# Will this change to a Trainium2 kernel pass its check?

The kernel runs 3 model parts in a row (w2v, aftf, olmo1) on the 8 cores of one Trainium2 chip. It is written with Tile and Bass and kept as a source tree under src/, which a build step joins into one file. The check builds it, runs it in the instruction-level simulator with the race detector on, and compares the outputs with a reference. The source before the change passes.

## The change

~~~diff
--- a/src/aftf/groups.py
+++ b/src/aftf/groups.py
@@ -1,8 +1,11 @@
 from types import SimpleNamespace
 from src.aftf.config import BA, BM, BUP, EPS, GA, GM, MINE
-ENTER = SimpleNamespace(T=MINE, z="zg2", h="x1_s", vec="vec2", gain=GA, bias=BA, bank=0)
-GROUP = SimpleNamespace(
-    T=MINE, mix="mix2_d", w="wo2", x="xC", z="zg2", h="h2_s", scratch="stg2", row=1, vec="vec2", gain=GM, bias=BM, eps=EPS, after="bd2", bank=0,
-    hd="h2_d", wup="wup2", hid="hid2", bup=BUP, wdn="wdn2", ps="p2_s", pd="p2_d", y="y2", all="y2_all",
-)
+ENTER = SimpleNamespace(T=MINE, at=0, z="zg2", h="x1_s", vec="vec2", gain=GA, bias=BA, bank=0)
+PROJECT = SimpleNamespace(T=MINE, mix="mix2_d", w="wo2", x="xC", z="zg2", scratch="stg2", row=1, eps=EPS, after="bd2", bank=0)
+def stripe(h):
+    return SimpleNamespace(
+        T=32, at=32 * h, z="zg2", h=f"h2_s{h}", vec="vec2", gain=GM, bias=BM, bank=2 * h, hd=f"h2_d{h}", wup="wup2", hid=f"hid2_{h}", bup=BUP,
+        wdn="wdn2", ps=f"p2_{h}_s", pd=f"p2_{h}_d", x="xC", y="y2",
+    )
+STRIPES = (stripe(0), stripe(1))
 
--- a/src/aftf/plan.py
+++ b/src/aftf/plan.py
@@ -20,13 +20,13 @@
     "mix2_s": (119 * KB, (128, 8, 64), BF16, 10, 12),
     "mix2_d": (120 * KB, (128, 8, 64), BF16, 10, 12),
     "xC": (110 * KB, (64, 1024), F32, 8, 15),
-    "zg2": (116 * KB, (64, 1024), BF16, 8, 15),
-    "h2_s": (124 * KB + 512, (128, 8, 64), BF16, 12, 14),
-    "h2_d": (127 * KB, (128, 8, 512), BF16, 12, 14),
-    "hid2": (155 * KB, (128, 4, 512), BF16, 14, 14),
-    "p2_s": (165 * KB, (128, 8, 512), BF16, 14, 15),
-    "p2_d": (173 * KB, (128, 8, 512), BF16, 14, 15),
-    "y2": (193 * KB, (64, 1024), BF16, 15, 17),
+    "zg2": (205 * KB, (64, 1024), BF16, 8, 15),
+    **{f"h2_s{h}": (124 * KB + 512 + 512 * h, (128, 8, 32), BF16, 12, 14) for h in range(2)},
+    **{f"h2_d{h}": ((127 + 4 * h) * KB, (128, 8, 256), BF16, 10, 14) for h in range(2)},
+    **{f"hid2_{h}": ((155 + 2 * h) * KB, (128, 4, 256), BF16, 14, 14) for h in range(2)},
+    **{f"p2_{h}_s{j}": ((165 + 4 * h + 2 * j) * KB, (128, 8, 128), BF16, 14, 15) for h in range(2) for j in range(2)},
+    **{f"p2_{h}_d{j}": ((173 + 4 * h + 2 * j) * KB, (128, 8, 128), BF16, 10, 15) for h in range(2) for j in range(2)},
+    "y2": (42 * KB, (64, 1024), BF16, 15, 17),
     "bo2": (199 * KB, (64, 1024), BF16, 5, 8),
     "bd2": (201 * KB, (64, 1024), BF16, 5, 15),
     "vec2": (197 * KB + 160, (128, 40), F32, 0, 15),
--- a/src/common/arena.py
+++ b/src/common/arena.py
@@ -1,5 +1,5 @@
 from src.common.types import BF16, F32
-SIZE = 205 * 1024
+SIZE = 207 * 1024
 PAIRS = 4
 def width(shape, dtype):
     n = 4 if dtype == F32 else 2
--- a/src/common/finish.py
+++ b/src/common/finish.py
@@ -2,16 +2,16 @@
 from src.common.types import ALU
 def run(K, p):
     nc, a, T = K.nc, K.A, p.T
-    pd, x, y = a[p.pd], a[p.x], a[p.y]
+    x, y, rows = a[p.x], a[p.y], slice(p.at, p.at + T)
     with section(K, "finish_" + p.y) as s:
         for half in range(2):
             ps, cols = a.bank(p.bank + half), slice(512 * half, 512 * half + 512)
+            pd = a[f"{p.pd}{half}"]
             for j in range(4):
                 for r in range(8):
-                    c = T * (4 * half + j)
-                    mm = nc.tensor.matmul(ps[0:T, 128 * j : 128 * j + 128], lhsT=pd[:, r, c : c + T], rhs=a["ident"][:, :], start=r == 0, stop=r == 7)
+                    mm = nc.tensor.matmul(ps[rows, 128 * j : 128 * j + 128], lhsT=pd[:, r, T * j : T * j + T], rhs=a["ident"][:, :], start=r == 0, stop=r == 7)
             s.dve.wait(s.pe.tick(mm))
-            s.dve.tick(nc.vector.tensor_tensor(out=y[:, cols], in0=x[:, cols], in1=ps[0:T, :], op=ALU.add))
-        s.last(s.pe, pd, a["ident"])
+            s.dve.tick(nc.vector.tensor_tensor(out=y[rows, cols], in0=x[rows, cols], in1=ps[rows, :], op=ALU.add))
+            s.last(s.pe, pd, a["ident"])
         s.last(s.dve, x, y, a.pair[p.bank // 2])
 
--- a/src/common/mlp.py
+++ b/src/common/mlp.py
@@ -24,11 +24,13 @@
                 mm = nc.tensor.matmul(ps, lhsT=w[:, k, 128 * j : 128 * j + 128], rhs=cols, start=k == 0, stop=k == 7)
             s.act.wait(s.pe.tick(mm))
             b, out = a[p.vec][:, p.bup + j : p.bup + j + 1], hid[:, j, r0 * T : r0 * T + nr * T]
+            s.last(s.pe, h, w)
+            s.last(s.act, hid, a[p.vec], a.pair[3])
             banks.give(s.act.tick(nc.scalar.activation(out=out, in_=ps, func=ACTF.Gelu_apprx_tanh, bias=b)))
             yield
 def down(K, s, p, banks, tiles):
     nc, a, T = K.nc, K.A, p.T
-    w, hid, out = a[p.wdn], a[p.hid], a[p.ps]
+    w, hid = a[p.wdn], a[p.hid]
     s.pe.wait(*banks.emptied[-1:])
     for j in tiles:
         for r0, nr in chunks(T):
@@ -37,22 +39,21 @@
                 mm = nc.tensor.matmul(ps, lhsT=w[:, k, 128 * j : 128 * j + 128], rhs=hid[:, k, r0 * T : r0 * T + nr * T], start=k == 0, stop=k == 3)
             e, copy = ((s.dve, nc.vector.tensor_copy), (s.act, nc.scalar.copy))[banks.i % 2]
             e.wait(s.pe.tick(mm))
-            banks.give(e.tick(copy(out[:, r0 : r0 + nr, T * j : T * j + T], ps.rearrange("p (s t) -> p s t", t=T))))
+            out = a[f"{p.ps}{j // 4}"]
+            s.last(s.pe, w, hid)
+            s.last(e, out, a.pair[3])
+            banks.give(e.tick(copy(out[:, r0 : r0 + nr, T * (j % 4) : T * (j % 4) + T], ps.rearrange("p (s t) -> p s t", t=T))))
             yield
 def run(K, p, ups=(), downs=(), beside=None, loads=()):
     a = K.A
     with section(K, f"mlp_{p.hid}_{len(ups)}{len(downs)}") as s:
-        banks, other = Banks(K, s), beside and beside(K, s)
-        for n, steps in ((2, up(K, s, p, banks, ups)), (1, down(K, s, p, banks, downs))):
-            for i, _ in enumerate(steps):
+        banks = Banks(K, s)
+        if beside:
+            beside.into(s)
+        for other, steps in ((None, up(K, s, p, banks, ups)), (beside, down(K, s, p, banks, downs))):
+            for _ in steps:
                 if banks.i == 1:
                     K.stream.put(K, s, loads, (s.pe, 1))
-                for _ in range(n if other else 0):
+                if other:
                     other.step()
-        if other:
-            other.close()
-        s.last(s.pe, *([a[p.hd], a[p.wup]] if ups else []), *([a[p.wdn]] if downs else []), a[p.hid])
-        s.last(s.act, a[p.hid], *([a[p.vec]] if ups else []), a.pair[3], *([a[p.ps]] if downs else []))
-        if downs:
-            s.last(s.dve, a[p.ps], a.pair[3])
 
--- a/src/common/project.py
+++ b/src/common/project.py
@@ -26,8 +26,8 @@
     z, h, vec, ps = a[p.z], a[p.h], a[p.vec], a.half(p.bank + 2)
     with section(K, "columns_" + p.h) as s:
         for k in range(8):
-            x = z[0:T, :].rearrange("p (f k) -> p f k", k=8)[:, :, k]
-            step = nc.tensor.transpose(ps[:, T * k : T * k + T], x, a["ident"][0:T, 0:T])
+            x = z[p.at : p.at + T, :].rearrange("p (f k) -> p f k", k=8)[:, :, k]
+            step = nc.tensor.transpose(ps[:, T * k : T * k + T], x, a["ident"][p.at : p.at + T, p.at : p.at + T])
         s.dve.wait(s.pe.tick(step))
         for k in range(8):
             s1, s2 = vec[:, p.gain + k : p.gain + k + 1], vec[:, p.bias + k : p.bias + k + 1]
--- a/src/common/section.py
+++ b/src/common/section.py
@@ -3,30 +3,31 @@
 def whole(t):
     return t[tuple(slice(None) for _ in t.shape)]
 class Clock:
-    def __init__(self, engine, sem):
-        self.engine, self.sem, self.n, self.seen = engine, sem, 0, {}
+    def __init__(self, section, engine, sem):
+        self.section, self.engine, self.sem, self.n, self.seen = section, engine, sem, 0, {}
     def tick(self, step):
         step.then_inc(self.sem, 1)
         self.n += 1
         return self, self.n
     def wait(self, *marks):
         for clock, n in marks:
-            if self.seen.get(clock, 0) < n:
+            if clock.section is self.section and self.seen.get(clock, 0) < n:
                 self.seen[clock] = n
                 self.engine.wait_ge(clock.sem, n)
 class Section:
     def __init__(self, nc, sems, done):
-        self.done, self.at_end, self.loads = done, [], {}
-        self.sp = Clock(nc.sync, None)
-        self.clocks = [Clock(getattr(nc, e), s) for e, s in zip(ENGINES, sems)]
+        self.done, self.at_end, self.loads = done, {}, {}
+        self.sp = Clock(self, nc.sync, None)
+        self.clocks = [Clock(self, getattr(nc, e), sem) for e, sem in zip(ENGINES, sems)]
         self.pe, self.act, self.dve, self.pool = self.clocks
     def free(self, mark, *tensors):
         self.done.setdefault((mark[0].sem, mark[1]), []).extend(map(whole, tensors))
     def last(self, clock, *tensors):
-        self.at_end.append((clock, tensors))
+        for t in tensors:
+            self.at_end[clock, t.name] = t
     def close(self):
-        for clock, tensors in self.at_end:
-            self.free((clock, clock.n), *tensors)
+        for (clock, _), t in self.at_end.items():
+            self.free((clock, clock.n), t)
         for c in self.clocks:
             if c.n:
                 self.done.setdefault((c.sem, c.n), [])
--- a/src/olmo1/plan.py
+++ b/src/olmo1/plan.py
@@ -7,16 +7,16 @@
     **{f"upw{i}": (GATE_AT[i] * KB + 8 * KB, (128, 2, 8, 256), BF16, (8, 9, 12, 13)[i], 16) for i in range(4)},
     **{f"dn{i}": (DOWN_AT[i] * KB, (128, 8, 2, 256), BF16, (15, 15, 14, 14)[i], 17) for i in range(4)},
     "z3_s": (67 * KB, (128, 16, 32), BF16, 15, 16),
-    "z3_d": (135 * KB, (128, 8, 512), BF16, 15, 16),
-    "sel": (42 * KB, (32, 224), BF16, 14, 17),
-    "sel_f": (43 * KB, (32, 224), F32, 14, 14),
+    "z3_d": (135 * KB, (128, 8, 512), BF16, 11, 16),
+    "sel": (44 * KB, (32, 224), BF16, 14, 17),
+    "sel_f": (45 * KB, (32, 224), F32, 14, 14),
     "res3": (20 * KB, (32, 8, 256), BF16, 16, 17),
     **{f"hid3_s{q}": ((173 + q) * KB, (128, 2, 256), BF16, 16, 17) for q in range(4)},
     **{f"hid3_d{q}": ((102 + 8 * q) * KB, (128, 8, 512), BF16, 16, 17) for q in range(4)},
     "sg0": (178 * KB, (128, 256), F32, 16, 16),
     "sg1": (179 * KB, (128, 256), F32, 16, 16),
     "y3": (177 * KB, (128, 2, 256), BF16, 17, 17),
-    "y2c": (151 * KB, (32, 8, 256), BF16, 15, 17),
+    "y2c": (16 * KB, (32, 8, 256), BF16, 15, 17),
     "vec3": (197 * KB + 320, (128, 16), F32, 0, 15),
     "vec3_b": (197 * KB + 384, (128, 16), BF16, 0, 5),
 }
--- a/src/schedule.py
+++ b/src/schedule.py
@@ -22,11 +22,12 @@
             stages(K)
 def stages(K):
     a, load_ = K.A, K.stream.issue
-    A, B, C = GROUP["A"], GROUP["B"], aftf_groups.GROUP
+    A, B, (C, D) = GROUP["A"], GROUP["B"], aftf_groups.STRIPES
     load_(K, "first", load.first(K))
     load.vectors(K)
+    load.biases(K)
     consts.make(K)
-    with exchange.round_of(K, 8, "h0_d0", "h0_d1", "mixA_d", "mixB_d", "hA_d", "hB_d", "pA_d", "x1_d"):
+    with exchange.round_of(K, 9, "h0_d0", "h0_d1", "mixA_d", "mixB_d", "hA_d", "hB_d", "pA_d0", "pA_d1", "x1_d"):
         w2v_enter.run(K, 0)
         load.cast(K)
         for b in range(2):
@@ -34,59 +35,76 @@
             gather_rows(K, f"h0_d{b}", f"h0_s{b}")
             if b == 0:
                 w2v_enter.run(K, 1)
+        load.residual(K)
         qkv.run(K, 0)
         qkv.run(K, 1, load.second(K) + aftf_load.early(K))
-        load.biases(K)
-        load.residual(K)
-        attend.run(K, w2v.A, (0, 1))
+        both = attend.Attend(K, (w2v.A, w2v.B))
+        attend.steps(K, both, 12)
         scatter(K, "mixA_d", "mixA_s")
         aftf_load.vectors(K)
         olmo1_load.vectors(K)
         aftf_load.biases(K)
+        attend.steps(K, both, 3)
         project.run(K, A)
+        attend.steps(K, both, 2)
         project.columns(K, A)
         gather_rows(K, "hA_d", "hA_s")
-        mlp.run(K, A, range(4), range(8), beside=lambda K, s: attend.Attend(K, s, w2v.B, (0, 1)))
-        scatter(K, "pA_d", "pA_s")
+        attend.steps(K, both, 4)
+        mlp.run(K, A, range(4))
+        mlp.run(K, A, downs=range(4), beside=both)
+        scatter(K, "pA_d0", "pA_s0")
+        mlp.run(K, A, downs=range(4, 8))
+        scatter(K, "pA_d1", "pA_s1")
         scatter(K, "mixB_d", "mixB_s")
         near.run(K)
+        finish.run(K, A)
+        enter.run(K, a["yA"])
+        load_(K, "olmo1_0", olmo1_load.gate_up(K, 0))
         project.run(K, B)
-        finish.run(K, A)
-        load_(K, "aftf_late", aftf_load.late(K) + olmo1_load.gate_up(K, 0))
-        enter.run(K, a["yA"])
+        project.columns(K, aftf_groups.ENTER)
+        gather_rows(K, "x1_d", "x1_s")
         project.columns(K, B)
         gather_rows(K, "hB_d", "hB_s")
-        project.columns(K, aftf_groups.ENTER)
-        gather_rows(K, "x1_d", "x1_s")
+        load_(K, "aftf_late", aftf_load.late(K))
+    mix.run(K)
     mlp.run(K, B, range(4), loads=olmo1_load.gate_up(K, 1))
-    with exchange.round_of(K, 5, "y0_root", "mix2_d", "h2_d", "p2_d", "pB_d"):
-        mix.run(K)
+    with exchange.round_of(K, 11, "y0_root", "mix2_d", "h2_d0", "h2_d1", "p2_0_d0", "p2_0_d1", "p2_1_d0", "p2_1_d1", "pB_d0", "pB_d1", "z3_d"):
         scatter(K, "mix2_d", "mix2_s")
-        stores.send_stripes(K, a["y0_root"], w2v.A.stripes, a["yA"])
-        mlp.run(K, B, downs=(0, 1, 2, 3, 4))
-        project.run(K, C)
-        mlp.run(K, B, downs=(5, 6))
-        project.columns(K, C)
-        gather_rows(K, "h2_d", "h2_s")
-        mlp.run(K, B, downs=(7,))
-        scatter(K, "pB_d", "pB_s")
-        mlp.run(K, C, range(4), range(8), loads=olmo1_load.gate_up(K, 2) + olmo1_load.gate_up(K, 3))
-        scatter(K, "p2_d", "p2_s")
-    with exchange.round_of(K, 3, "y0_root", "y1_root", "z3_d"):
-        finish.run(K, B)
-        load_(K, "olmo1_4", olmo1_load.down(K, 0) + olmo1_load.down(K, 1) + olmo1_load.down(K, 2) + olmo1_load.down(K, 3))
+        mlp.run(K, B, downs=(0, 1, 2, 3))
+        project.run(K, aftf_groups.PROJECT)
+        mlp.run(K, B, downs=(4, 5))
+        for p in (C, D):
+            project.columns(K, p)
+            gather_rows(K, p.hd, p.h)
+        mlp.run(K, B, downs=(6, 7))
+        mlp.run(K, C, range(4), range(4), loads=olmo1_load.gate_up(K, 2) + olmo1_load.gate_up(K, 3))
+        scatter(K, "p2_0_d0", "p2_0_s0")
+        mlp.run(K, C, downs=range(4, 8))
+        scatter(K, "p2_0_d1", "p2_0_s1")
+        mlp.run(K, D, range(4))
         finish.run(K, C)
         olmo1_enter.run(K, a["y2"])
+        mlp.run(K, D, downs=range(2))
         olmo1_enter.columns(K)
         exchange.gather(K, a["z3_d"][:, :, :], a["z3_s"][:, :, :].rearrange("p c t -> p (c t)"))
-        stores.send_stripes(K, a["y0_root"], w2v.B.stripes, a["yB"])
-        stores.send_stripes(K, a["y1_root"], ((0, 1), (256, 1)), a["y2"])
-    down.selector(K)
-    with exchange.round_of(K, 6, "res3", "hid3_d0", "hid3_d1", "hid3_d2", "hid3_d3", "y2_root"):
+        scatter(K, "pB_d0", "pB_s0")
+        scatter(K, "pB_d1", "pB_s1")
+        mlp.run(K, D, downs=range(2, 8))
+        scatter(K, "p2_1_d0", "p2_1_s0")
+        scatter(K, "p2_1_d1", "p2_1_s1")
+        stores.send_stripes(K, a["y0_root"], w2v.A.stripes, a["yA"])
+        finish.run(K, B)
+        finish.run(K, D)
+    with exchange.round_of(K, 8, "y0_root", "y1_root", "res3", "hid3_d0", "hid3_d1", "hid3_d2", "hid3_d3", "y2_root"):
         scatter(K, "res3", "y2c")
+        down.selector(K)
+        load_(K, "olmo1_4", olmo1_load.down(K, 0) + olmo1_load.down(K, 1) + olmo1_load.down(K, 2) + olmo1_load.down(K, 3))
         for q in range(4):
             gateup.quarter(K, q)
             exchange.gather(K, a[f"hid3_d{q}"][:, :, :], a[f"hid3_s{q}"][:, :, :].rearrange("p j t -> p (j t)"))
+            if q == 0:
+                stores.send_stripes(K, a["y0_root"], w2v.B.stripes, a["yB"])
+                stores.send_stripes(K, a["y1_root"], ((0, 1), (256, 1)), a["y2"])
         stores.store(K, 0, a["y0_root"])
         stores.store(K, 1, a["y1_root"])
         down.run(K)
--- a/src/w2v/attend.py
+++ b/src/w2v/attend.py
@@ -3,7 +3,7 @@
 from src.w2v.config import BLOCK
 def units(g, b):
     q0, n = g.spans[b]
-    return [(b, e, q0 + 128 * i, 128 * i) for i in range(n // 128) for e in range(2)] + [(b, None, q0 + n - 64, n - 64)]
+    return [(g, b, e, q0 + 128 * i, 128 * i) for i in range(n // 128) for e in range(2)] + [(g, b, None, q0 + n - 64, n - 64)]
 def pieces(g, b):
     q, end = g.spans[b][0], sum(g.spans[b])
     while q < end:
@@ -11,84 +11,89 @@
         yield q - g.spans[b][0], q // 256, q % 256 // 32, (stop - q) // 32
         q = stop
 class Attend:
-    def __init__(self, K, s, g, blocks):
-        self.K, self.s, self.g, self.blocks, self.i = K, s, g, blocks, 0
-        self.todo = [u for b in blocks for u in units(g, b)]
-        self.ends = {sum(u[0] <= b for u in self.todo): b for b in blocks}
+    def __init__(self, K, groups):
+        self.K, self.s, self.i = K, None, 0
+        self.todo = [u for g in groups for b in range(2) for u in units(g, b)]
         self.exps, self.scaled, self.flipped, self.copied, self.mixed = [], [], [], [], []
+    def into(self, s):
+        self.s = s
+        return self
+    def ends(self, i):
+        return 0 <= i < len(self.todo) and (i + 1 == len(self.todo) or self.todo[i + 1][:2] != self.todo[i][:2])
     def step(self):
-        K, s, g, i, n, copied = self.K, self.s, self.g, self.i, len(self.todo), self.copied
+        K, s, i, n = self.K, self.s, self.i, len(self.todo)
         if i < n:
-            self.exps.append(weigh(K, s, g, self.todo[i], i, self.exps[i - 2 : i - 1], self.flipped[i - 4 : i - 3]))
+            self.exps.append(weigh(K, s, self.todo[i], i, self.exps[-2:-1], self.flipped[i - 4 : i - 3]))
         if 0 <= i - 1 < n:
             self.scaled.append(scale(K, s, i - 1, self.exps[i - 1]))
         if 0 <= i - 4 < n:
-            copied.append(copy(K, s, self.todo[i - 4], i - 4, self.flipped[i - 4]))
+            self.copied.append(copy(K, s, self.todo[i - 4], i - 4, self.flipped[i - 4]))
         if 0 <= i - 3 < n:
-            self.flipped.append(flip(K, s, i - 3, self.scaled[i - 3], copied[-1:]))
-        if i - 4 in self.ends:
-            self.mixed.append(mix(K, s, g, self.ends[i - 4], copied[i - 6 : i - 4], self.mixed[-1:]))
+            self.flipped.append(flip(K, s, i - 3, self.scaled[i - 3], self.copied[-1:]))
+        if self.ends(i - 4):
+            self.mixed.append(mix(K, s, *self.todo[i - 4][:2], self.copied[-2:], self.mixed[-1:]))
         self.i += 1
-        return self.i < n + 5
-    def close(self):
-        while self.step():
-            pass
-        s, g, a, blocks = self.s, self.g, self.K.A, self.blocks
-        s.last(s.pe, a["q" + g.name], a["kT"], a["v"], a["ident"], *(a[f"p{i}"] for i in range(4)), *(a[f"pT{2 * b + e}"] for b in blocks for e in range(2)))
-        s.last(s.dve, a[f"mix{g.name}_s"], a["att1"], a.pair[2])
-        s.last(s.act, a.pair[0], a.pair[1], a.pair[2])
-def weigh(K, s, g, unit, i, pair_free, p_free):
+def weigh(K, s, unit, i, pair_free, p_free):
     nc, a = K.nc, K.A
-    b, e, q0, _ = unit
-    q, kT, ps, p, st = a["q" + g.name], a["kT"], a.pair[i % 2], a[f"p{i % 4}"], a["att1"][:, i, :]
+    g, b, e, q0, _ = unit
+    q, kT, pair, p, att = a["q" + g.name], a["kT"], a.pair[i % 2], a[f"p{i % 4}"], a["att1"]
+    st = att[:, i, :]
     s.pe.wait(*pair_free)
     for half in range(2):
         c = BLOCK * b + 320 * half
         for e1 in (0, 1) if e is None else (e,):
             rows = slice(64 * e1, 64 * e1 + 64)
-            out, cols = (ps[rows, half, 0:320], slice(q0, q0 + 64)) if e is None else (ps[:, half, 0:320], slice(q0, q0 + 128))
+            out, cols = (pair[rows, half, 0:320], slice(q0, q0 + 64)) if e is None else (pair[:, half, 0:320], slice(q0, q0 + 128))
             step = nc.tensor.matmul(out, lhsT=q[rows, cols], rhs=kT[rows, c : c + 320], start=True, stop=True)
     s.dve.wait(s.pe.tick(step))
-    top = s.dve.tick(nc.vector.tensor_reduce(out=st[:, 0:1], in_=ps[:, :, 0:320], axis=AX.XY, op=ALU.max, negate=True))
+    top = s.dve.tick(nc.vector.tensor_reduce(out=st[:, 0:1], in_=pair[:, :, 0:320], axis=AX.XY, op=ALU.max, negate=True))
     s.act.wait(top, *p_free)
     out = p[:, :].rearrange("p (h c) -> p h c", h=2)
-    return s.act.tick(nc.scalar.activation(out=out, in_=ps[:, :, 0:320], func=ACTF.Exp, bias=st[:, 0:1], scale=1.0, accum_out=st[:, 1:2]))
+    s.last(s.pe, q, kT)
+    s.last(s.act, pair, att, p)
+    return s.act.tick(nc.scalar.activation(out=out, in_=pair[:, :, 0:320], func=ACTF.Exp, bias=st[:, 0:1], scale=1.0, accum_out=st[:, 1:2]))
 def scale(K, s, i, ready):
-    nc, p, st = K.nc, K.A[f"p{i % 4}"], K.A["att1"][:, i, :]
+    nc, p, att = K.nc, K.A[f"p{i % 4}"], K.A["att1"]
+    st = att[:, i, :]
     s.dve.wait(ready)
     s.dve.wait(s.dve.tick(nc.vector.reciprocal(st[:, 2:3], st[:, 1:2])))
+    s.last(s.dve, p, att)
     return s.dve.tick(nc.vector.tensor_scalar(out=p[:, :], in0=p[:, :], scalar1=st[:, 2:3], scalar2=None, op0=ALU.mult))
 def flip(K, s, i, ready, bank_free):
     nc, p, ps = K.nc, K.A[f"p{i % 4}"], K.A.half(4)
     s.pe.wait(ready, *bank_free)
     for r in range(5):
         step = nc.tensor.transpose(ps[:, 128 * r : 128 * r + 128], p[:, 128 * r : 128 * r + 128], K.A["ident"][:, :])
+    s.last(s.pe, p, K.A["ident"], K.A.pair[2])
     return s.pe.tick(step)
 def copy(K, s, unit, i, ready):
     nc, a = K.nc, K.A
-    b, e, _, c = unit
+    _, b, e, _, c = unit
     cols = a.half(4)[:, 0:640].rearrange("p (r t) -> p r t", r=5)
     clock, put = (s.dve, nc.vector.tensor_copy) if i % 4 == 3 else (s.act, nc.scalar.copy)
     clock.wait(ready)
-    if e is None:
-        put(a[f"pT{2 * b}"][:, :, c : c + 64], cols[:, :, 0:64])
-        return clock.tick(put(a[f"pT{2 * b + 1}"][:, :, c : c + 64], cols[:, :, 64:128]))
-    return clock.tick(put(a[f"pT{2 * b + e}"][:, :, c : c + 128], cols))
+    for e1 in (0, 1) if e is None else (e,):
+        pT, n = a[f"pT{2 * b + e1}"], 64 if e is None else 128
+        step = put(pT[:, :, c : c + n], cols[:, :, 64 * e1 : 64 * e1 + 64] if e is None else cols)
+        s.last(clock, pT, a.pair[2])
+    return clock.tick(step)
 def mix(K, s, g, b, ready, bank_free):
     nc, a, n = K.nc, K.A, g.spans[b][1]
-    out = a.bank(5)[:, 0:n]
+    out, mixed = a.bank(5)[:, 0:n], a[f"mix{g.name}_s"]
     s.pe.wait(*ready, *bank_free)
     for r in range(5):
         for e in range(2):
-            rows = slice(64 * e, 64 * e + 64)
-            step = nc.tensor.matmul(out[rows, :], lhsT=a["v"][:, 5 * b + r, rows], rhs=a[f"pT{2 * b + e}"][:, r, 0:n], start=r == 0, stop=r == 4)
+            rows, pT = slice(64 * e, 64 * e + 64), a[f"pT{2 * b + e}"]
+            step = nc.tensor.matmul(out[rows, :], lhsT=a["v"][:, 5 * b + r, rows], rhs=pT[:, r, 0:n], start=r == 0, stop=r == 4)
+            s.last(s.pe, pT, a["v"])
     s.dve.wait(s.pe.tick(step))
     for c, h, s0, ns in pieces(g, b):
-        dst = a[f"mix{g.name}_s"][:, s0 : s0 + ns, 32 * h : 32 * h + 32]
-        src = out[:, c : c + 32 * ns].rearrange("p (s i) -> p s i", i=32)
-        step = nc.vector.tensor_copy(dst, src)
+        step = nc.vector.tensor_copy(mixed[:, s0 : s0 + ns, 32 * h : 32 * h + 32], out[:, c : c + 32 * ns].rearrange("p (s i) -> p s i", i=32))
+    s.last(s.dve, mixed, a.pair[2])
     return s.dve.tick(step)
-def run(K, g, blocks):
-    with section(K, f"attend{g.name}{blocks[0]}") as s:
-        Attend(K, s, g, blocks).close()
+def steps(K, attend, n):
+    with section(K, f"attend{attend.i}") as s:
+        attend.into(s)
+        for _ in range(n):
+            attend.step()
 
--- a/src/w2v/enter.py
+++ b/src/w2v/enter.py
@@ -3,7 +3,7 @@
 from src.common.section import section
 from src.w2v.config import EPS
 from src.w2v.load import BA, GA
-COLUMNS = [SimpleNamespace(T=80, z=f"xe{b}", h=f"h0_s{b}", vec="vec1", gain=GA, bias=BA, bank=2 * b) for b in range(2)]
+COLUMNS = [SimpleNamespace(T=80, at=0, z=f"xe{b}", h=f"h0_s{b}", vec="vec1", gain=GA, bias=BA, bank=2 * b) for b in range(2)]
 def run(K, b):
     nc, a = K.nc, K.A
     x, sc = a[f"xe{b}"], a["st1"][0:80, b, :]
--- a/src/w2v/groups.py
+++ b/src/w2v/groups.py
@@ -5,7 +5,7 @@
     n = g.name
     return SimpleNamespace(
         T=g.mine, mix=f"mix{n}_d", w="wo1", x="x" + n, z="zg", h=f"h{n}_s", scratch="stg1", row="AB".index(n), vec="vec1", gain=GM, bias=BM, eps=EPS,
-        after="bd1", bank=bank, hd=f"h{n}_d", wup="wup1", hid="hid" + n, bup=BUP, wdn="wdn1", ps=f"p{n}_s", pd=f"p{n}_d", y="y" + n, all=f"y{n}_all",
+        after="bd1", bank=bank, hd=f"h{n}_d", wup="wup1", hid="hid" + n, bup=BUP, wdn="wdn1", ps=f"p{n}_s", pd=f"p{n}_d", y="y" + n, at=0,
     )
 GROUP = {"A": names(A, 0), "B": names(B, 0)}
 
--- a/src/w2v/load.py
+++ b/src/w2v/load.py
@@ -9,14 +9,13 @@
         t = K.A[f"xe{b}"]
         out.append((t, t[0:64, :], x[bass.ds(K.rank * 64 + 640 * b, 64), :]))
         out.append((t, t[64:80, :], x[bass.ds(K.rank * 16 + 640 * b + 512, 16), :]))
-    return out + [folded(K, f"w{n}1", "w2v_w_" + n) for n in "kqv"]
-def second(K):
-    rest = []
     for g in (A, B):
         t = K.A[f"x{g.name}b"]
         for h, (start, step) in enumerate(g.stripes):
-            rest.append((t, t[32 * h : 32 * h + 32, :], rows(K.ins["w2v_x"], start, step, K.rank * 32, 32)))
-    return rest + [blocked(K, "wo1", "w2v_w_o"), folded(K, "wup1", "w2v_w_up"), blocked(K, "wdn1", "w2v_w_down")]
+            out.append((t, t[32 * h : 32 * h + 32, :], rows(x, start, step, K.rank * 32, 32)))
+    return out + [folded(K, f"w{n}1", "w2v_w_" + n) for n in "vkq"]
+def second(K):
+    return [blocked(K, "wo1", "w2v_w_o"), folded(K, "wup1", "w2v_w_up"), blocked(K, "wdn1", "w2v_w_down")]
 def vectors(K):
     nc, i, s = K.nc, K.ins, K.A["vec1_b"]
     for name, c, n in (("g_a", GA, 8), ("b_a", BA, 8), ("b_q", BQ, 1), ("b_k", BK, 1), ("b_v", BV, 1), ("g_m", GM, 8), ("b_m", BM, 8)):
@@ -31,5 +30,5 @@
 def residual(K):
     for g in (A, B):
         x = K.A["x" + g.name]
-        K.nc.gpsimd.tensor_tensor(out=x[:, :], in0=K.A[f"x{g.name}b"][:, :], in1=K.A["bo1"][0 : g.mine, :], op=ALU.add)
+        K.nc.vector.tensor_tensor(out=x[:, :], in0=K.A[f"x{g.name}b"][:, :], in1=K.A["bo1"][0 : g.mine, :], op=ALU.add)
 
--- a/src/w2v/plan.py
+++ b/src/w2v/plan.py
@@ -34,10 +34,10 @@
     "hB_d": (143 * KB, (128, 8, 768), BF16, 0, 9),
     "hidA": (155 * KB, (128, 4, 512), BF16, 6, 6),
     "hidB": (159 * KB, (128, 4, 768), BF16, 9, 11),
-    "pA_s": (165 * KB, (128, 8, 512), BF16, 6, 8),
-    "pA_d": (173 * KB, (128, 8, 512), BF16, 0, 8),
-    "pB_s": (181 * KB, (128, 8, 768), BF16, 11, 13),
-    "pB_d": (143 * KB, (128, 8, 768), BF16, 11, 13),
+    **{f"pA_s{h}": (165 * KB + 4096 * h, (128, 8, 256), BF16, 6, 8) for h in range(2)},
+    **{f"pA_d{h}": (173 * KB + 4096 * h, (128, 8, 256), BF16, 0, 8) for h in range(2)},
+    **{f"pB_s{h}": (181 * KB + 6144 * h, (128, 8, 384), BF16, 11, 13) for h in range(2)},
+    **{f"pB_d{h}": (143 * KB + 6144 * h, (128, 8, 384), BF16, 11, 13) for h in range(2)},
     "yA": (193 * KB, (64, 1024), BF16, 8, 10),
     "yB": (195 * KB, (96, 1024), BF16, 13, 14),
     "vec1_b": (199 * KB, (128, 40), BF16, 0, 0),
~~~

## Review

The diff moves tiles in several plan tables, splits others, moves biases, residual and w2v loads, and reorders src/schedule.py. Which files make up src/, and where are the tile tables, the loads and the exchange rounds kept?

~~~text
$ wc -l src/*
    1 src/NAME
    3 src/aftf/config.py
   14 src/aftf/enter.py
    7 src/aftf/groups.py
   22 src/aftf/load.py
   57 src/aftf/mix.py
   24 src/aftf/near.py
   37 src/aftf/plan.py
  206 src/build.py
   28 src/common/arena.py
   15 src/common/consts.py
   21 src/common/context.py
   37 src/common/exchange.py
   16 src/common/finish.py
   57 src/common/mlp.py
   16 src/common/norms.py
   37 src/common/project.py
   39 src/common/section.py
   11 src/common/stores.py
   26 src/common/stream.py
    5 src/common/types.py
    6 src/main.py
    2 src/olmo1/config.py
   26 src/olmo1/down.py
   31 src/olmo1/enter.py
   22 src/olmo1/gateup.py
   15 src/olmo1/load.py
   22 src/olmo1/plan.py
   98 src/schedule.py
    8 src/shards.py
   93 src/w2v/attend.py
   22 src/w2v/config.py
   15 src/w2v/enter.py
   10 src/w2v/groups.py
   34 src/w2v/load.py
   51 src/w2v/plan.py
   45 src/w2v/qkv.py
 1179 total
~~~

The listing shows src/w2v/load.py with 34 lines, and the diff moves the xAb and xBb loads there and residual from gpsimd to vector. Which engine writes bo1, and does anything in this file put a wait between biases and residual?

~~~text
$ cat -n src/w2v/load.py | sed -n '1,34p'
1	from concourse import bass
2	from src.common.stream import blocked, folded
3	from src.common.types import ALU
4	from src.w2v.config import A, B, rows
5	GA, BA, BQ, BK, BV, GM, BM, BUP = 0, 8, 16, 17, 18, 19, 27, 35
6	def first(K):
7	    x, out = K.ins["w2v_x"], []
8	    for b in range(2):
9	        t = K.A[f"xe{b}"]
10	        out.append((t, t[0:64, :], x[bass.ds(K.rank * 64 + 640 * b, 64), :]))
11	        out.append((t, t[64:80, :], x[bass.ds(K.rank * 16 + 640 * b + 512, 16), :]))
12	    return out + [folded(K, f"w{n}1", "w2v_w_" + n) for n in "kqv"]
13	def second(K):
14	    rest = []
15	    for g in (A, B):
16	        t = K.A[f"x{g.name}b"]
17	        for h, (start, step) in enumerate(g.stripes):
18	            rest.append((t, t[32 * h : 32 * h + 32, :], rows(K.ins["w2v_x"], start, step, K.rank * 32, 32)))
19	    return rest + [blocked(K, "wo1", "w2v_w_o"), folded(K, "wup1", "w2v_w_up"), blocked(K, "wdn1", "w2v_w_down")]
20	def vectors(K):
21	    nc, i, s = K.nc, K.ins, K.A["vec1_b"]
22	    for name, c, n in (("g_a", GA, 8), ("b_a", BA, 8), ("b_q", BQ, 1), ("b_k", BK, 1), ("b_v", BV, 1), ("g_m", GM, 8), ("b_m", BM, 8)):
23	        nc.scalar.dma_start(out=s[:, c : c + n], in_=i["w2v_" + name][:].rearrange("(p k) -> p k", k=n))
24	    nc.scalar.dma_start(out=s[:, BUP : BUP + 4], in_=i["w2v_b_up"][:].rearrange("(j p) -> p j", p=128), allow_slow_non_contiguous=True)
25	def cast(K):
26	    K.nc.gpsimd.tensor_copy(K.A["vec1"][:, 0:39], K.A["vec1_b"][:, 0:39])
27	def biases(K):
28	    nc, i, a = K.nc, K.ins, K.A
29	    nc.scalar.dma_start(out=a["bo1"][:, :], in_=i["w2v_b_o"][:].unsqueeze(0).broadcast_to([96, 1024]))
30	    nc.scalar.dma_start(out=a["bd1"][:, :], in_=i["w2v_b_down"][:].unsqueeze(0).broadcast_to([96, 1024]))
31	def residual(K):
32	    for g in (A, B):
33	        x = K.A["x" + g.name]
34	        K.nc.gpsimd.tensor_tensor(out=x[:, :], in0=K.A[f"x{g.name}b"][:, :], in1=K.A["bo1"][0 : g.mine, :], op=ALU.add)
~~~

The listing shows src/w2v/plan.py with 51 lines, and the diff edits its pA, pB tables. Which byte ranges and stages do xAb, xBb, bo1, the weights and the gathered tiles hold?

~~~text
$ cat -n src/w2v/plan.py | sed -n '1,51p'
1	from src.common.types import BF16, F32
2	KB = 1024
3	PLAN = {
4	    **{f"xe{b}": ((155 + 2 * b) * KB, (80, 1024), BF16, 0, 0) for b in range(2)},
5	    **{f"h0_s{b}": (159 * KB + 1280 * b, (128, 8, 80), BF16, 0, 1) for b in range(2)},
6	    **{f"h0_d{b}": (10 * KB * b, (128, 8, 640), BF16, 0, 1) for b in range(2)},
7	    "wq1": (121 * KB, (128, 8, 128), BF16, 0, 1),
8	    "wk1": (123 * KB, (128, 8, 128), BF16, 0, 1),
9	    "wv1": (125 * KB, (128, 8, 128), BF16, 0, 1),
10	    "vT": (190 * KB, (128, 640), BF16, 1, 1),
11	    "qA": (46 * KB, (128, 512), BF16, 1, 6),
12	    "qB": (47 * KB, (128, 768), BF16, 1, 6),
13	    "kT": (48 * KB + 512, (128, 1280), BF16, 1, 6),
14	    "v": (51 * KB, (128, 10, 128), BF16, 1, 6),
15	    "p0": (54 * KB, (128, 640), BF16, 2, 6),
16	    "p1": (54 * KB + 1280, (128, 640), BF16, 2, 6),
17	    "p2": (54 * KB + 2560, (128, 640), BF16, 2, 6),
18	    "p3": (54 * KB + 3840, (128, 640), BF16, 2, 6),
19	    **{f"pT{i}": ((0, 181)[i // 2] * KB + 4480 * (i % 2), (128, 5, 448), BF16, 2, 6) for i in range(4)},
20	    "wo1": (70 * KB, (128, 8, 1024), BF16, 0, 7),
21	    "wup1": (86 * KB, (128, 8, 512), BF16, 0, 9),
22	    "wdn1": (94 * KB, (128, 4, 1024), BF16, 0, 11),
23	    "xA": (102 * KB, (64, 1024), F32, 0, 8),
24	    "xB": (106 * KB, (96, 1024), F32, 0, 13),
25	    "xAb": (110 * KB, (64, 1024), BF16, 0, 1),
26	    "xBb": (112 * KB, (96, 1024), BF16, 0, 1),
27	    "mixA_s": (114 * KB, (128, 8, 64), BF16, 2, 4),
28	    "mixA_d": (115 * KB, (128, 8, 64), BF16, 0, 4),
29	    "mixB_s": (116 * KB, (128, 8, 96), BF16, 3, 7),
30	    "mixB_d": (117 * KB + 512, (128, 8, 96), BF16, 0, 7),
31	    "hA_s": (121 * KB, (128, 8, 64), BF16, 4, 6),
32	    "hB_s": (122 * KB, (128, 8, 96), BF16, 7, 9),
33	    "hA_d": (127 * KB, (128, 8, 512), BF16, 0, 6),
34	    "hB_d": (143 * KB, (128, 8, 768), BF16, 0, 9),
35	    "hidA": (155 * KB, (128, 4, 512), BF16, 6, 6),
36	    "hidB": (159 * KB, (128, 4, 768), BF16, 9, 11),
37	    "pA_s": (165 * KB, (128, 8, 512), BF16, 6, 8),
38	    "pA_d": (173 * KB, (128, 8, 512), BF16, 0, 8),
39	    "pB_s": (181 * KB, (128, 8, 768), BF16, 11, 13),
40	    "pB_d": (143 * KB, (128, 8, 768), BF16, 11, 13),
41	    "yA": (193 * KB, (64, 1024), BF16, 8, 10),
42	    "yB": (195 * KB, (96, 1024), BF16, 13, 14),
43	    "vec1_b": (199 * KB, (128, 40), BF16, 0, 0),
44	    "vec1": (197 * KB, (128, 40), F32, 0, 13),
45	    "bo1": (66 * KB, (96, 1024), BF16, 0, 1),
46	    "bd1": (68 * KB, (96, 1024), BF16, 0, 13),
47	    "st1": (62 * KB + 512, (128, 2, 16), F32, 0, 1),
48	    "stg1": (197 * KB + 768, (128, 2, 16), F32, 4, 13),
49	    "att1": (63 * KB, (128, 20, 4), F32, 2, 6),
50	    "zg": (64 * KB, (96, 1024), BF16, 4, 7),
51	}
~~~

Both bias and residual lines are raw instructions: bo1 is written by a scalar DMA at line 29 and residual at line 34 reads it and xAb. In the plan bo1 and xAb have stages 0 to 1, and xA 102 KB starts below xAb 110 KB. pT0 to pT3 and att1 serve both groups. How does a section order itself against the work outside and against other sections?

~~~text
$ cat -n src/common/section.py | sed -n '1,39p'
1	from contextlib import contextmanager
2	ENGINES = ("tensor", "scalar", "vector", "gpsimd")
3	def whole(t):
4	    return t[tuple(slice(None) for _ in t.shape)]
5	class Clock:
6	    def __init__(self, engine, sem):
7	        self.engine, self.sem, self.n, self.seen = engine, sem, 0, {}
8	    def tick(self, step):
9	        step.then_inc(self.sem, 1)
10	        self.n += 1
11	        return self, self.n
12	    def wait(self, *marks):
13	        for clock, n in marks:
14	            if self.seen.get(clock, 0) < n:
15	                self.seen[clock] = n
16	                self.engine.wait_ge(clock.sem, n)
17	class Section:
18	    def __init__(self, nc, sems, done):
19	        self.done, self.at_end, self.loads = done, [], {}
20	        self.sp = Clock(nc.sync, None)
21	        self.clocks = [Clock(getattr(nc, e), s) for e, s in zip(ENGINES, sems)]
22	        self.pe, self.act, self.dve, self.pool = self.clocks
23	    def free(self, mark, *tensors):
24	        self.done.setdefault((mark[0].sem, mark[1]), []).extend(map(whole, tensors))
25	    def last(self, clock, *tensors):
26	        self.at_end.append((clock, tensors))
27	    def close(self):
28	        for clock, tensors in self.at_end:
29	            self.free((clock, clock.n), *tensors)
30	        for c in self.clocks:
31	            if c.n:
32	                self.done.setdefault((c.sem, c.n), [])
33	@contextmanager
34	def section(K, name):
35	    done = {}
36	    with K.nc.named_scope(name), K.tc.tile_critical(name=name, done=done):
37	        s = Section(K.nc, K.sems, done)
38	        yield s
39	        s.close()
~~~

The diff raises SIZE in src/common/arena.py to 207 KB, puts zg2 at 205 KB, and the diff adds a section field to the Clock. How does the arena allocate?

~~~text
$ grep -rnE 'tile|alloc|release|free|SIZE|wait|sem|def |class |add_dep|critical' src/common/arena.py
2:SIZE = 205 * 1024
4:def width(shape, dtype):
9:def check(plan):
12:        assert hi <= SIZE and lo % 32 == 0, f"{n} ends at {hi}"
15:class Arena:
16:    def __init__(self, nc, slab, plan):
19:        self.t = {n: nc.alloc_sbuf_tensor_at(n, list(s), t, offset=base + o) for n, (o, s, t, _, _) in plan.items()}
22:        self.pair = [nc.alloc_psum_tensor(f"pair{i}", [128, 2, 512], F32) for i in range(PAIRS)]
23:    def __getitem__(self, name):
25:    def bank(self, i):
27:    def half(self, i):
~~~

src/schedule.py is the file that the diff reorders most. In what frame do the stages run?

~~~text
$ cat -n src/schedule.py | sed -n '1,60p'
1	from src.aftf import enter, mix, near
2	from src.aftf import groups as aftf_groups
3	from src.aftf import load as aftf_load
4	from src.aftf import plan as aftf_plan
5	from src.common import arena, consts, exchange, finish, mlp, project, stores
6	from src.common.context import Kernel
7	from src.olmo1 import down, gateup
8	from src.olmo1 import enter as olmo1_enter
9	from src.olmo1 import load as olmo1_load
10	from src.olmo1 import plan as olmo1_plan
11	from src.w2v import attend, load, qkv
12	from src.w2v import enter as w2v_enter
13	from src.w2v import config as w2v
14	from src.w2v import plan as w2v_plan
15	from src.w2v.groups import GROUP
16	PLAN = {**consts.PLAN, **w2v_plan.PLAN, **aftf_plan.PLAN, **olmo1_plan.PLAN}
17	def run(tc, ins, outs):
18	    nc = tc.nc
19	    with nc.sbuf_tensor("arena", [128, arena.SIZE // 4], arena.F32) as slab:
20	        K = Kernel(tc, ins, outs, arena.Arena(nc, slab, PLAN))
21	        with tc.manual_schedule():
22	            stages(K)
23	def stages(K):
24	    a, load_ = K.A, K.stream.issue
25	    A, B, C = GROUP["A"], GROUP["B"], aftf_groups.GROUP
26	    load_(K, "first", load.first(K))
27	    load.vectors(K)
28	    consts.make(K)
29	    with exchange.round_of(K, 8, "h0_d0", "h0_d1", "mixA_d", "mixB_d", "hA_d", "hB_d", "pA_d", "x1_d"):
30	        w2v_enter.run(K, 0)
31	        load.cast(K)
32	        for b in range(2):
33	            project.columns(K, w2v_enter.COLUMNS[b])
34	            gather_rows(K, f"h0_d{b}", f"h0_s{b}")
35	            if b == 0:
36	                w2v_enter.run(K, 1)
37	        qkv.run(K, 0)
38	        qkv.run(K, 1, load.second(K) + aftf_load.early(K))
39	        load.biases(K)
40	        load.residual(K)
41	        attend.run(K, w2v.A, (0, 1))
42	        scatter(K, "mixA_d", "mixA_s")
43	        aftf_load.vectors(K)
44	        olmo1_load.vectors(K)
45	        aftf_load.biases(K)
46	        project.run(K, A)
47	        project.columns(K, A)
48	        gather_rows(K, "hA_d", "hA_s")
49	        mlp.run(K, A, range(4), range(8), beside=lambda K, s: attend.Attend(K, s, w2v.B, (0, 1)))
50	        scatter(K, "pA_d", "pA_s")
51	        scatter(K, "mixB_d", "mixB_s")
52	        near.run(K)
53	        project.run(K, B)
54	        finish.run(K, A)
55	        load_(K, "aftf_late", aftf_load.late(K) + olmo1_load.gate_up(K, 0))
56	        enter.run(K, a["yA"])
57	        project.columns(K, B)
58	        gather_rows(K, "hB_d", "hB_s")
59	        project.columns(K, aftf_groups.ENTER)
60	        gather_rows(K, "x1_d", "x1_s")
~~~

Section.close frees tensors at final clock counts, the arena maps every plan name to a fixed offset, and stages runs under manual_schedule. The diff changes round counts 8, 5, 3, 6 to 9, 11, 8. What do exchange.round_of, gather and scatter claim and wait for?

~~~text
$ grep -rnE . src/common/exchange.py
1:from contextlib import contextmanager
2:from concourse import mybir
3:from concourse.replica_groups import get_cc_xor_peer_info
4:from src.common.section import whole
5:from src.common.types import CORES, GROUPS
6:@contextmanager
7:def round_of(K, transfers, *filled):
8:    outs = [whole(K.A[n]) for n in filled]
9:    with K.tc.collective(replica_groups=GROUPS, shared_outs=outs, sems=transfers) as cc:
10:        K.round = (cc, iter(cc.sems))
11:        yield
12:        assert next(K.round[1], None) is None, "the round has transfers left"
13:def send(K, dst, src, **how):
14:    cc, sems = K.round
15:    arrived = next(sems)
16:    with K.nc.named_scope("send_" + src.tensor.name):
17:        inc = cc.remote_dma_broadcast_einops(dst, src, remote_sem=arrived, **how)
18:        cc.wait_inc(arrived, inc, acquire=[dst])
19:def gather(K, dst, src):
20:    send(K, dst, src, repeat="R p c -> S p R c")
21:def scatter(K, dst, src):
22:    send(K, dst, src, rearrange="R p S c -> S p R c")
23:def to_root(K, dst, parts):
24:    cc, sems = K.round
25:    arrived = next(sems)
26:    for place, src in parts(0):
27:        K.nc.gpsimd.dma_start(out=place, in_=src)
28:    for arm in K.tc.SwitchCoreId([mybir.EngineType.Pool], n=128):
29:        rank = arm.logical % CORES
30:        if rank:
31:            peer = get_cc_xor_peer_info(arm.logical, rank)
32:            for place, src in parts(rank):
33:                cc.remote_dma(place, src, remote_sem=arrived, pid=peer.peer_pid, routing_id=peer.peer_routing_id, dma_engine_mask=peer.peer_dma_mask)
34:        else:
35:            masks = [get_cc_xor_peer_info(arm.logical + r, r).peer_dma_mask for r in range(1, CORES)]
36:            cc.wait_entry_barrier(synchronizes=[whole(dst)])
37:            cc.wait_inc(arrived, len(parts(0)) * sum(m.bit_count() for m in masks), acquire=[whole(dst)])
~~~

round_of passes the named tiles as shared_outs, and each send takes one of the round's semaphores. By the diff, round one has nine sends, including two for pA. Hazards: bytes of moved y2, y2c and zg2, and the earlier first stage of z3_d; waits dropped across sections; row slices. Which aftf tiles lie at 16, 42, 116, 127 to 143 and 205 KB?

~~~text
$ cat -n src/aftf/plan.py | sed -n '1,37p'
1	from src.common.types import BF16, F32
2	KB = 1024
3	PLAN = {
4	    "pos": (42 * KB, (128, 4, 512), BF16, 0, 9),
5	    "nearT": (16 * KB, (128, 4, 512), BF16, 6, 10),
6	    "wq2": (22 * KB, (128, 8, 128), BF16, 0, 10),
7	    "wk2": (24 * KB, (128, 8, 128), BF16, 0, 10),
8	    "wv2": (20 * KB, (128, 8, 128), BF16, 0, 10),
9	    "wup2": (26 * KB, (128, 8, 512), BF16, 0, 14),
10	    "wdn2": (34 * KB, (128, 4, 1024), BF16, 0, 14),
11	    "wo2": (70 * KB, (128, 8, 1024), BF16, 8, 12),
12	    "x1_s": (123 * KB + 512, (128, 8, 64), BF16, 8, 10),
13	    "x1_d": (135 * KB, (128, 8, 512), BF16, 0, 10),
14	    "heT": (62 * KB, (128, 512), BF16, 10, 10),
15	    "hvT": (63 * KB, (128, 512), BF16, 10, 10),
16	    "sig": (64 * KB, (128, 512), BF16, 10, 10),
17	    "heN": (65 * KB, (128, 4, 128), BF16, 10, 10),
18	    "hvN": (66 * KB, (128, 4, 128), BF16, 10, 10),
19	    "rden": (114 * KB, (128, 512), F32, 10, 10),
20	    "mix2_s": (119 * KB, (128, 8, 64), BF16, 10, 12),
21	    "mix2_d": (120 * KB, (128, 8, 64), BF16, 10, 12),
22	    "xC": (110 * KB, (64, 1024), F32, 8, 15),
23	    "zg2": (116 * KB, (64, 1024), BF16, 8, 15),
24	    "h2_s": (124 * KB + 512, (128, 8, 64), BF16, 12, 14),
25	    "h2_d": (127 * KB, (128, 8, 512), BF16, 12, 14),
26	    "hid2": (155 * KB, (128, 4, 512), BF16, 14, 14),
27	    "p2_s": (165 * KB, (128, 8, 512), BF16, 14, 15),
28	    "p2_d": (173 * KB, (128, 8, 512), BF16, 14, 15),
29	    "y2": (193 * KB, (64, 1024), BF16, 15, 17),
30	    "bo2": (199 * KB, (64, 1024), BF16, 5, 8),
31	    "bd2": (201 * KB, (64, 1024), BF16, 5, 15),
32	    "vec2": (197 * KB + 160, (128, 40), F32, 0, 15),
33	    "vec2_b": (198 * KB, (128, 40), BF16, 0, 5),
34	    "stg2": (197 * KB + 512, (128, 3, 16), F32, 4, 15),
35	    "negmax": (198 * KB + 512, (128, 8), F32, 5, 10),
36	    "bkrow": (198 * KB + 128, (1, 128), BF16, 0, 10),
37	}
~~~

The diff puts the olmo1 tiles y2c at 16 KB and sel at 44 KB, and gives z3_d from stage 11. Where do GATE_AT and DOWN_AT put the weight tiles, and which olmo1 tiles lie over tiles that the reordered stages still use?

~~~text
$ cat -n src/olmo1/plan.py | sed -n '1,22p'
1	from src.common.types import BF16, F32
2	KB = 1024
3	GATE_AT = (0, 46, 86, 70)
4	DOWN_AT = (26, 34, 181, 143)
5	PLAN = {
6	    **{f"gate{i}": (GATE_AT[i] * KB, (128, 2, 8, 256), BF16, (8, 9, 12, 13)[i], 16) for i in range(4)},
7	    **{f"upw{i}": (GATE_AT[i] * KB + 8 * KB, (128, 2, 8, 256), BF16, (8, 9, 12, 13)[i], 16) for i in range(4)},
8	    **{f"dn{i}": (DOWN_AT[i] * KB, (128, 8, 2, 256), BF16, (15, 15, 14, 14)[i], 17) for i in range(4)},
9	    "z3_s": (67 * KB, (128, 16, 32), BF16, 15, 16),
10	    "z3_d": (135 * KB, (128, 8, 512), BF16, 15, 16),
11	    "sel": (42 * KB, (32, 224), BF16, 14, 17),
12	    "sel_f": (43 * KB, (32, 224), F32, 14, 14),
13	    "res3": (20 * KB, (32, 8, 256), BF16, 16, 17),
14	    **{f"hid3_s{q}": ((173 + q) * KB, (128, 2, 256), BF16, 16, 17) for q in range(4)},
15	    **{f"hid3_d{q}": ((102 + 8 * q) * KB, (128, 8, 512), BF16, 16, 17) for q in range(4)},
16	    "sg0": (178 * KB, (128, 256), F32, 16, 16),
17	    "sg1": (179 * KB, (128, 256), F32, 16, 16),
18	    "y3": (177 * KB, (128, 2, 256), BF16, 17, 17),
19	    "y2c": (151 * KB, (32, 8, 256), BF16, 15, 17),
20	    "vec3": (197 * KB + 320, (128, 16), F32, 0, 15),
21	    "vec3_b": (197 * KB + 384, (128, 16), BF16, 0, 5),
22	}
~~~

The diff gives the aftf groups PROJECT, ENTER and two stripes, the last two kinds with a row offset at, and columns now reads from p.at. Which fields, rows and PSUM pairs do project.run and project.columns use, and which accesses do they release?

~~~text
$ grep -rnE . src/common/project.py
1:from src.common import norms
2:from src.common.section import section
3:from src.common.types import ALU
4:def run(K, p):
5:    nc, a = K.nc, K.A
6:    mix, w, x, z, T = a[p.mix], a[p.w], a[p.x], a[p.z], p.T
7:    sc = a[p.scratch][0:T, p.row, :]
8:    with section(K, "project_" + p.x) as s:
9:        for half in range(2):
10:            ps, cols = a.bank(p.bank + half), slice(512 * half, 512 * half + 512)
11:            for r in range(8):
12:                mm = nc.tensor.matmul(ps[0:T, :], lhsT=mix[:, r, :], rhs=w[:, r, cols], start=r == 0, stop=r == 7)
13:            s.dve.wait(s.pe.tick(mm))
14:            s.dve.wait(s.dve.tick(nc.vector.tensor_tensor(out=x[:, cols], in0=x[:, cols], in1=ps[0:T, :], op=ALU.add)))
15:            ready = s.dve.tick(nc.vector.bn_stats(out=sc[:, 2 + 6 * half : 8 + 6 * half], in_=x[:, cols]))
16:        ready = norms.rstd(s, nc, sc, p.eps, a["power"][0:T, 0:1], norms.mean_var(s, nc, sc, ready))
17:        s.dve.wait(ready)
18:        ready = s.dve.tick(norms.normalize(nc, z[0:T, :], x[:, :], sc))
19:        s.pool.wait(ready)
20:        s.pool.tick(nc.gpsimd.tensor_tensor(out=x[:, :], in0=x[:, :], in1=a[p.after][0:T, :], op=ALU.add))
21:        s.last(s.pe, mix, w)
22:        s.last(s.dve, z, a.pair[p.bank // 2])
23:        s.last(s.pool, x, a[p.scratch], a["power"], a[p.after])
24:def columns(K, p):
25:    nc, a, T = K.nc, K.A, p.T
26:    z, h, vec, ps = a[p.z], a[p.h], a[p.vec], a.half(p.bank + 2)
27:    with section(K, "columns_" + p.h) as s:
28:        for k in range(8):
29:            x = z[0:T, :].rearrange("p (f k) -> p f k", k=8)[:, :, k]
30:            step = nc.tensor.transpose(ps[:, T * k : T * k + T], x, a["ident"][0:T, 0:T])
31:        s.dve.wait(s.pe.tick(step))
32:        for k in range(8):
33:            s1, s2 = vec[:, p.gain + k : p.gain + k + 1], vec[:, p.bias + k : p.bias + k + 1]
34:            step = nc.vector.tensor_scalar(out=h[:, k, :], in0=ps[:, T * k : T * k + T], scalar1=s1, scalar2=s2, op0=ALU.mult, op1=ALU.add)
35:        s.dve.tick(step)
36:        s.last(s.pe, z, a["ident"])
37:        s.last(s.dve, h, vec, a.pair[p.bank // 2 + 1])
~~~

Project adds into x, normalizes to z, and columns uses half(p.bank + 2), so in columns the stripes use pairs 1 and 2. By the diff olmo1_enter follows finish for the first stripe only. Which rows of y2 does it read?

~~~text
$ grep -rnE 'def (put|issue|__init__|enter|run|columns|quarter)|y\[|y2c|[^o]z3|self\.(slot|n|sem|i|free|ring|queue)|dma_start|\.loads|0:32|32, :|yield |SIZE|base =' src/olmo1
src/olmo1/down.py:8:def run(K):
src/olmo1/down.py:24:                    s.dve.tick(nc.vector.tensor_copy(y[:, i, :], out[i]))
src/olmo1/gateup.py:3:def quarter(K, q):
src/olmo1/gateup.py:5:    z, hid = a["z3_d"], a[f"hid3_s{q}"]
src/olmo1/plan.py:9:    "z3_s": (67 * KB, (128, 16, 32), BF16, 15, 16),
src/olmo1/plan.py:10:    "z3_d": (135 * KB, (128, 8, 512), BF16, 15, 16),
src/olmo1/plan.py:19:    "y2c": (151 * KB, (32, 8, 256), BF16, 15, 17),
src/olmo1/enter.py:5:def run(K, y):
src/olmo1/enter.py:7:    sc, z, x = a["stg2"][0:32, 2, :], a["zg2"], y[0:32, :]
src/olmo1/enter.py:10:        s.dve.wait(norms.rstd(s, nc, sc, EPS, a["power"][0:32, 0:1], ready))
src/olmo1/enter.py:11:        s.dve.tick(norms.normalize(nc, z[0:32, :], x, sc))
src/olmo1/enter.py:14:def columns(K):
src/olmo1/enter.py:16:    z, z3, vec, ps = a["zg2"], a["z3_s"], a["vec3"], a.half(2)
src/olmo1/enter.py:19:            x = z[0:32, :].rearrange("p (f k) -> p f k", k=8)[:, :, k]
src/olmo1/enter.py:20:            step = nc.tensor.transpose(ps[:, 32 * k : 32 * k + 32], x, a["ident"][0:32, 0:32])
src/olmo1/enter.py:24:            step = nc.vector.tensor_scalar(out=z3[:, c, :], in0=src, scalar1=vec[:, c : c + 1], scalar2=None, op0=ALU.mult)
src/olmo1/enter.py:27:            step = nc.vector.tensor_copy(a["y2c"][:, 4 * h : 4 * h + 4, :].rearrange("p s n -> p (s n)"), a["y2"][0:32, :])
src/olmo1/enter.py:30:        s.last(s.dve, vec, a["y2"], a["y2c"])
src/olmo1/enter.py:31:        s.free((s.dve, 1), z3, a.pair[1])
src/olmo1/load.py:3:    nc.scalar.dma_start(out=s[:, :].rearrange("p (h k) -> p h k", h=2), in_=K.ins["olmo1_g_m"][:].rearrange("(h p k) -> p h k", h=2, k=8))
~~~

The diff grows SIZE from 205 to 207 KB, and the slab is one SBUF tensor of that size; the program puts zg2 in the last 2 KB. How many bytes of SBUF per partition does the library give on this chip?

~~~text
$ grep -rnE '(2[0-9]{2}|192) ?(\*|KiB|KB|kB)|[Ss][Bb][Uu][Ff][_A-Z]*(SIZE|BYTES|CAPACITY)|sbuf_(size|bytes|capacity|limit)|usable' docs
(library or docs, not printed)
~~~

olmo1/enter.py lines 7 and 27 take rows 0:32 of y2, which the first stripe's finish fills; line 11 writes rows 0:32 of zg2 and line 19 reads them. The stream's hand-out of loads was not shown. The memory page gives about 207.87 KiB per partition usable on trn2 after the reserves it lists, so a 207 KB slab fits if little else is allocated. Still open: stream.py, the place of the root tiles, and how Tile applies releases. Does the changed kernel pass?

## Verdict

1. The change moves y2, y2c, sel and zg2, lets z3_d start at an earlier stage, splits the p tiles, halves the aftf MLP into row stripes, runs attention over several sections, and loads and adds w2v biases earlier.
2. Memory: zg2 takes 205 to 207 KB, clear of mixB_d at 117.5 KB. The usable limit is about 207.87 KiB. z3_d (135 to 143 KB) shares bytes with x1_d, but mix.run now precedes round two. pB_d starts at 143 KB. y2 replaces pos at 42 KB and y2c replaces nearT at 16 KB. The dn2 load over pB_s still comes after finish B.
3. Attention: cross-section waits are dropped by Clock.wait; the diff instead releases pair, p, att1, pT and the mix tiles on their engines' clocks, so Tile likely orders the next section. Within a section, mix waits for the last two copies.
4. Rounds: the nine and eleven sends of rounds one and two match their counts in the diff. Round three's eighth goes to y2_root.
5. Rows: olmo1/enter.py reads rows 0:32 of y2, which the first stripe's finish completes, and writes rows 0:32 of zg2 itself.
6. Residual: load.py line 34 reads bo1, which line 29 writes, and xAb, and Tile likely orders these; vector instead of gpsimd likely changes only the engine.
7. Open: stream.py, the root tiles' place, and Tile's handling of released marks. The weightiest risk is step 3; it likely holds.

Forecast: passes.

## The check

~~~text
tile_stack_w2v_aftf_olmo1.py: 35 modules, 1036 lines
Relative error of output 0 in the simulator: 3.563e-03
Relative error of output 1 in the simulator: 4.766e-03
Relative error of output 2 in the simulator: 5.773e-03
1 passed
~~~

## What the pass rests on

The changed kernel passed with relative errors 3.563e-03, 4.766e-03 and 5.773e-03. The diff moves zg2 from 116 KB to 205 KB, and mixB_d lies at 117.5 KB. With the old offset, would the plan check refuse, given stages 8 to 15 and 0 to 7?

~~~text
$ cat -n src/common/arena.py | sed -n '1,28p'
1	from src.common.types import BF16, F32
2	SIZE = 207 * 1024
3	PAIRS = 4
4	def width(shape, dtype):
5	    n = 4 if dtype == F32 else 2
6	    for d in shape[1:]:
7	        n *= d
8	    return n
9	def check(plan):
10	    rows = [(o, o + width(s, t), a, b, n) for n, (o, s, t, a, b) in plan.items()]
11	    for i, (lo, hi, a, b, n) in enumerate(rows):
12	        assert hi <= SIZE and lo % 32 == 0, f"{n} ends at {hi}"
13	        for lo2, hi2, a2, b2, n2 in rows[:i]:
14	            assert hi <= lo2 or hi2 <= lo or b < a2 or b2 < a, f"{n} and {n2} share bytes in stages {max(a, a2)}..{min(b, b2)}"
15	class Arena:
16	    def __init__(self, nc, slab, plan):
17	        check(plan)
18	        base = nc.lookup_mloc(slab).addr
19	        self.t = {n: nc.alloc_sbuf_tensor_at(n, list(s), t, offset=base + o) for n, (o, s, t, _, _) in plan.items()}
20	        for name, shape in (("y0_root", [1280, 1024]), ("y1_root", [512, 1024]), ("y2_root", [256, 2048])):
21	            self.t[name] = nc.dram_tensor(name, shape, BF16)
22	        self.pair = [nc.alloc_psum_tensor(f"pair{i}", [128, 2, 512], F32) for i in range(PAIRS)]
23	    def __getitem__(self, name):
24	        return self.t[name]
25	    def bank(self, i):
26	        return self.pair[i // 2][:, i % 2, :]
27	    def half(self, i):
28	        return self.pair[i // 2][:, i % 2, :].bitcast(BF16)
~~~

The ENTER group names zg2, and the diff runs enter before project.run(K, B), which reads mixB_d. Does aftf/enter.py write zg2, over which rows and on which engine?

~~~text
$ cat -n src/aftf/enter.py | sed -n '1,14p'
1	from src.aftf.config import EPS
2	from src.common import norms
3	from src.common.section import section
4	from src.common.types import ALU
5	def run(K, x):
6	    nc, a = K.nc, K.A
7	    sc = a["stg2"][0:64, 0, :]
8	    with section(K, "enter_aftf") as s:
9	        ready = norms.mean_var(s, nc, sc, norms.stats(s, nc, x, sc))
10	        s.dve.wait(norms.rstd(s, nc, sc, EPS, a["power"][0:64, 0:1], ready))
11	        s.dve.tick(norms.normalize(nc, a["zg2"][:, :], x[:, :], sc))
12	        s.pool.tick(nc.gpsimd.tensor_tensor(out=a["xC"][:, :], in0=x[:, :], in1=a["bo2"][:, :], op=ALU.add))
13	        s.last(s.dve, x, a["zg2"], a["stg2"])
14	        s.last(s.pool, x, a["xC"], a["bo2"], a["power"])
~~~

The plan rows for zg2 and mixB_d must be known exactly as they stand in the changed tree. Which lines place tiles between 116 and 119 KB, and what do they read now?

~~~text
$ grep -rnE 'zg2|mixB_|\(11[4-9] \* KB' src
src/olmo1/enter.py:7:    sc, z, x = a["stg2"][0:32, 2, :], a["zg2"], y[0:32, :]
src/olmo1/enter.py:16:    z, z3, vec, ps = a["zg2"], a["z3_s"], a["vec3"], a.half(2)
src/schedule.py:30:    with exchange.round_of(K, 9, "h0_d0", "h0_d1", "mixA_d", "mixB_d", "hA_d", "hB_d", "pA_d0", "pA_d1", "x1_d"):
src/schedule.py:58:        scatter(K, "mixB_d", "mixB_s")
src/aftf/groups.py:3:ENTER = SimpleNamespace(T=MINE, at=0, z="zg2", h="x1_s", vec="vec2", gain=GA, bias=BA, bank=0)
src/aftf/groups.py:4:PROJECT = SimpleNamespace(T=MINE, mix="mix2_d", w="wo2", x="xC", z="zg2", scratch="stg2", row=1, eps=EPS, after="bd2", bank=0)
src/aftf/groups.py:7:        T=32, at=32 * h, z="zg2", h=f"h2_s{h}", vec="vec2", gain=GM, bias=BM, bank=2 * h, hd=f"h2_d{h}", wup="wup2", hid=f"hid2_{h}", bup=BUP,
src/aftf/plan.py:19:    "rden": (114 * KB, (128, 512), F32, 10, 10),
src/aftf/plan.py:20:    "mix2_s": (119 * KB, (128, 8, 64), BF16, 10, 12),
src/aftf/plan.py:23:    "zg2": (205 * KB, (64, 1024), BF16, 8, 15),
src/aftf/enter.py:11:        s.dve.tick(norms.normalize(nc, a["zg2"][:, :], x[:, :], sc))
src/aftf/enter.py:13:        s.last(s.dve, x, a["zg2"], a["stg2"])
src/w2v/plan.py:27:    "mixA_s": (114 * KB, (128, 8, 64), BF16, 2, 4),
src/w2v/plan.py:28:    "mixA_d": (115 * KB, (128, 8, 64), BF16, 0, 4),
src/w2v/plan.py:29:    "mixB_s": (116 * KB, (128, 8, 96), BF16, 3, 7),
src/w2v/plan.py:30:    "mixB_d": (117 * KB + 512, (128, 8, 96), BF16, 0, 7),
~~~

The arena check compares stages by plan only, so 116 KB with stages 8 to 15 would be accepted beside mixB_d with 0 to 7. aftf/enter.py line 11 writes all of zg2 on vector, and the changed order runs enter before project.run(K, B). What does the run report with zg2 back at 116 KB?

The placement of zg2 at 205 KB keeps mixB_d (117.5 to 119 KB) intact while enter.run now precedes project.run(K, B). At 116 KB, zg2 spans 116 to 118 KB and shares 512 bytes per partition with mixB_d on partitions 0 to 63. The stage check does not see it, because it compares 8 to 15 with 0 to 7. The normalize at aftf/enter.py line 11 should overwrite the arrived mixB_d, and the matmul at project.py line 12 should then read bytes last written through zg2.

~~~diff
--- a/src/aftf/plan.py
+++ b/src/aftf/plan.py
@@ -20,7 +20,7 @@
     "mix2_s": (119 * KB, (128, 8, 64), BF16, 10, 12),
     "mix2_d": (120 * KB, (128, 8, 64), BF16, 10, 12),
     "xC": (110 * KB, (64, 1024), F32, 8, 15),
-    "zg2": (205 * KB, (64, 1024), BF16, 8, 15),
+    "zg2": (116 * KB, (64, 1024), BF16, 8, 15),
     **{f"h2_s{h}": (124 * KB + 512 + 512 * h, (128, 8, 32), BF16, 12, 14) for h in range(2)},
     **{f"h2_d{h}": ((127 + 4 * h) * KB, (128, 8, 256), BF16, 10, 14) for h in range(2)},
     **{f"hid2_{h}": ((155 + 2 * h) * KB, (128, 4, 256), BF16, 14, 14) for h in range(2)},
~~~

Bad read: the build should succeed, and the run should stop in project.run for group B, at the matmul of src/common/project.py line 12, with mixB_d potentially conflicting with zg2.

~~~text
tile_stack_w2v_aftf_olmo1.py: 35 modules, 1036 lines
E   concourse.bass_interp.WorkerFailure: Worker process crashed during simulation: 3 (exit code 1), 4 (exit code 1), 5 (exit code 1), 6 (exit code 1), 7 (exit code 1), 8 (exit code 1)
E   Worker 3 raised RuntimeError: Attempt to read data for sbuf tensor timed_kernel/mixB_d_130 (id: 43) accessed memory that's potentially conflicting with
E     - timed_kernel/zg2_174 (debug: Some(OpDebugInfo(OpDebugInfoData { op_name: None, tensorizer_id: None, filename: Some("tile_stack_w2v_aftf_olmo1.py"), lineno: Some(377), bass_funcname: Some("common_arena__Arena.__init__"), kernel_name: Some("test_tile_stack_w2v_aftf_olmo1:timed_kernel"), 
E    [len(self.mem_ids) = 140]
E   caused by RuntimeError: in instruction I-1359: OpDebugInfo(OpDebugInfoData { op_name: None, tensorizer_id: None, filename: Some("tile_stack_w2v_aftf_olmo1.py"), lineno: Some(529), bass_funcname: Some("common_project__run"), kernel_name: Some("test_tile_stack_w2v_aftf_olmo1:timed_kernel/project_xB"), 
E   (The other workers' errors are in this exception's `raised`, and on stderr.)
1 failed
~~~

## Why

In the changed src/schedule.py, enter.run of aftf writes zg2 before project.run(K, B) reads mixB_d, and src/aftf/plan.py moves zg2 from 116 KB to 205 KB, clear of mixB_d at 117.5 to 119 KB. With only that offset put back, the check in src/common/arena.py accepted the plan, since stages 8 to 15 and 0 to 7 do not meet, and worker 3 failed in project_xB reading mixB_d, potentially conflicting with zg2. The runs do not isolate the attention releases, the round counts or the earlier loads.

In these versions, zg2 and mixB_d held where project.run(K, B) came before enter.run although they shared bytes, and where enter.run came first and they shared none; enter.run first with shared bytes failed.

Read before the verdict: src/w2v/load.py:1-34, src/w2v/plan.py:1-51, src/common/section.py:1-39, src/schedule.py:1-60, src/aftf/plan.py:1-37, src/olmo1/plan.py:1-22.
